# Will this change to a Trainium2 kernel pass its check?

The kernel runs 3 model parts in a row (loftr, citri, dsdec) on the 8 cores of one Trainium2 chip. It is written with Tile and Bass and kept as a source tree under src/, which a build step joins into one file. The check builds it, runs it in the instruction-level simulator with the race detector on, and compares the outputs with a reference. The source before the change passes.

## The change

~~~diff
--- a/src/dsdec/query.py
+++ b/src/dsdec/query.py
@@ -4,7 +4,7 @@
 from src.common.gemm import product
 def project(k, n):
     nc, a = k.nc, k.a
-    q, r, kv = a.f32(1)[:, 0:96], a.f32(2)[0:64, 0:96], a.f32(3)[0:48, 0:72]
+    q, r = a.f32(1)[:, 0:96], a.f32(2)[0:64, 0:96]
     nc.scalar.wait_ge(k.dve, n.dve)
     nc.scalar.activation(out=a.x3q[:], in_=a.x3[:], func=AF.Square).then_inc(k.act, 1)
     stream.wait(nc.tensor, k, WQ)
@@ -19,8 +19,6 @@
     product(k, a.f32(5)[:, 0:48], ((a.ones10[:], a.x3q[:, b, :]) for b in range(8))).then_inc(k.pe, 1)
     product(k, a.f32(0)[0:48, 0:1], ((a.x3q[:, b, :], a.ones10[:, 0:1]) for b in range(8))).then_inc(k.pe, 1)
     heads(r, 128, 64)
-    nc.tensor.wait_ge(k.small.latent, 16)
-    product(k, kv, ((a.x3[:, i % 8, :], a.wkv[:, i, :]) for i in range(16))).then_inc(k.pe, 1)
     for i, (out, src, m) in enumerate(((a.r3[:], a.f32(5)[:, 0:48], 128), (a.r3c[:], a.f32(0)[0:48, 0:1], 48))):
         nc.scalar.wait_ge(k.pe, n.pe + i + 2)
         nc.scalar.activation(out=out, in_=src, func=AF.Ln, bias=a.eps[:m, 1:2]).then_inc(k.act, 1)
@@ -30,12 +28,8 @@
     for pe, (out, src, m) in ((1, (a.qn, q, 128)), (4, (a.qr, r, 64))):
         nc.vector.wait_ge(k.pe, n.pe + pe)
         nc.vector.tensor_tensor(out[:], src.rearrange("p (h t) -> p h t", h=2), spread(a.r3[0:m, :], 1, 2), OP.mult).then_inc(k.dve, 1)
-    return n._replace(pe=n.pe + 5, act=n.act + 5, dve=n.dve + 2)
-def latents(k, n, pe, act, mark):
-    k.nc.scalar.wait_ge(k.act, act)
-    k.nc.scalar.wait_ge(k.pe, pe)
-    k.nc.scalar.activation(out=k.a.kvs[:], in_=k.a.f32(3)[0:48, 0:72], func=AF.Copy, scale=k.a.r3c[:, 0:1]).then_inc(mark, 1)
-def absorb(k, n, q, mark):
+    return n._replace(pe=n.pe + 4, act=n.act + 5, dve=n.dve + 2)
+def absorb(k, n, q, mark, kvs):
     nc, a = k.nc, k.a
     nc.tensor.wait_ge(k.act, q.act)
     nc.tensor.wait_ge(k.dve, q.dve - 1)
@@ -44,14 +38,20 @@
             at = (2 * c + h) * 48
             ins = nc.tensor.matmul(a.f32(5)[:, at:at + 48], a.wukT[:, h, c * 128:c * 128 + 128], a.qn[:, h, :], start=True, stop=True)
     ins.then_inc(k.pe, 1)
+    nc.tensor.wait_ge(k.small.latent, 16)
+    kv = a.f32(3)[0:48, 0:72]
+    product(k, kv, ((a.x3[:, i % 8, :], a.wkv[:, i, :]) for i in range(16))).then_inc(k.pe, 1)
     nc.tensor.wait_ge(k.dve, q.dve)
     nc.tensor.matmul(a.f32(0)[0:64, 0:96], a.turn[:], a.qr[:].rearrange("p h t -> p (h t)"), start=True, stop=True).then_inc(k.pe, 1)
     nc.scalar.wait_ge(k.pe, n.pe + 1)
     qs = a.qs[:].rearrange("p s i b -> p i s b")
     nc.scalar.copy(qs[:, 0:8], a.f32(5)[:, 0:384].rearrange("p (i s b) -> p i s b", i=8, s=8)).then_inc(mark, 1)
-    nc.vector.wait_ge(k.pe, n.pe + 2)
+    nc.scalar.wait_ge(k.act, q.act)
+    nc.scalar.wait_ge(k.pe, n.pe + 2)
+    nc.scalar.activation(out=a.kvs[:], in_=kv, func=AF.Copy, scale=a.r3c[:, 0:1]).then_inc(kvs, 1)
+    nc.vector.wait_ge(k.pe, n.pe + 3)
     nc.vector.tensor_copy(qs[0:64, 8:10], a.f32(0)[0:64, 0:96].rearrange("p (i s b) -> p i s b", i=2, s=8)).then_inc(mark, 1)
-    return n._replace(pe=n.pe + 2)
+    return n._replace(pe=n.pe + 3)
 def scatter(k):
     exchange.broadcast(k.tc, (k.a.kvall[:], k.a.kvs[:], dict(rearrange="R (S b) c -> S b R c")),
                        (k.a.qall[:].rearrange("p r i b -> p r (i b)"), k.a.qs[:].rearrange("p s i b -> p (s i b)"), dict(rearrange="R p (S f) -> S p R f")))
--- a/src/schedule.py
+++ b/src/schedule.py
@@ -122,11 +122,11 @@
         n = w = down.own(k, n, range(5, 8))
         n = gate.forward(k, n)
         n = q = query3.project(k, n)
+        n = query3.absorb(k, n, q, k.mark.qs, k.mark.kvs)
+        k.nc.tensor.wait_ge(k.mark.qs, 2)
+        k.nc.tensor.wait_ge(k.mark.kvs, 1)
         n = h = down.scaled(k, n, w.pe)
-        query3.latents(k, n, q.pe, q.act, k.mark.kvs)
         n = down.received(k, n)
-        n = query3.absorb(k, n, q, k.mark.qs)
-        k.nc.tensor.wait_ge(k.mark.qs, 2)
         n = cache.rotary(k, n, (1, 2, 3))
         n = g = down.gated(k, n, h.act)
         consts.warm(k, 6, 10)
~~~

## Review

The diff moves the latent product and kvs activation into absorb in src/dsdec/query.py and calls absorb before down.scaled in src/schedule.py. From the schedule hunk: what does src/schedule.py lines 85 to 150 place before and after these calls, and which counts are passed on?

~~~text
$ cat -n src/schedule.py | sed -n '80,156p'
80	                return n
81	            k.nc.scalar.wait_ge(k.act, n.act)
82	            k.nc.scalar.nop().then_inc(k.mark.norm3, 1)
83	            k.nc.scalar.preload_act_table_set("gelu_apprx_tanh_and_others")
84	            return out.copy(k, cache.turned(k, n, 2, two), pe[0] + 2, (1, 2))
85	        n = norm2.run(k, n, c, fill)
86	        k.nc.vector.wait_ge(k.dve, n.dve)
87	        k.nc.vector.nop().then_inc(k.mark.h3, 1)
88	        k.nc.scalar.wait_ge(k.act, n.act)
89	        k.nc.scalar.nop().then_inc(k.mark.y0r, 1)
90	        close(k, n, "dense")
91	    k.tc.no_sync_barrier()
92	    return n, pe[3], two
93	def half(k, n, pe, two):
94	    with section(k, "pair", "01237", plan2.PAIR, ("gate", 3, "e2s psend", "45")):
95	        n = vectors.pad(k, n, k.a.wgate)
96	        dve = n.dve
97	        n = cache.copied(k, n, 2, two, pe)
98	        n = up.run(k, n, True, dve)
99	        n = vectors.gains(k, n, k.a.wq3, 0, 384, stream.landed(k, plan3.WQ))
100	        before = n.act
101	        stream.behind(k, 2)
102	        stream.run(k, plan3.LAT[3], [load3.cache(k, 3), load3.cache(k, 4), load3.rotary(k), load2.excite(k)])
103	        load3.latent(k)
104	        n = up.run(k, n, False, free=[before - 3 + b for b in range(4)], between=down.rows(k, n, before))
105	        n = n._replace(pe=n.pe + 1)
106	        n = gate.sums(k, n, k.mark.gate)
107	        m, act = n, n.act
108	        n = down.partial(k, n, range(1), act)
109	        n = gate.squeeze(k, n, k.mark.gate)
110	        n = vectors.gains(k, n, k.a.wkv, 0, 72, (k.small.latent, 16))
111	        n = down.partial(k, n, range(1, 8), act)
112	        close(k, n, "pair")
113	    return n
114	def third(k, n):
115	    a = k.a
116	    with section(k, "gate", "01234567", plan3.GATE, ("kvs", 1, "kvs"), ("qs", 2, "qs y1r")):
117	        stream.behind(k, 3)
118	        stream.run(k, plan3.LAT[5], load3.third(k))
119	        n = down.own(k, n, range(5))
120	        t = cache.turn_keys(k, n, 5)
121	        n = gate.excite(k, t, lambda n: cache.copy_keys(k, n, 5, t.pe))
122	        n = w = down.own(k, n, range(5, 8))
123	        n = gate.forward(k, n)
124	        n = q = query3.project(k, n)
125	        n = h = down.scaled(k, n, w.pe)
126	        query3.latents(k, n, q.pe, q.act, k.mark.kvs)
127	        n = down.received(k, n)
128	        n = query3.absorb(k, n, q, k.mark.qs)
129	        k.nc.tensor.wait_ge(k.mark.qs, 2)
130	        n = cache.rotary(k, n, (1, 2, 3))
131	        n = g = down.gated(k, n, h.act)
132	        consts.warm(k, 6, 10)
133	        n = cache.latents(k, n, 3, ((4, 0, 0), (5, 7, 0), (4, 0, 1)))
134	        n = out2.turn(k, n, g.dve, k.mark.y1r)
135	        consts.warm(k, 1, 14)
136	        close(k, n, "gate")
137	    return n
138	def fourth(k, n):
139	    with section(k, "attend", "01234567", plan3.ATTEND, ("mixs", 1, "mixs")):
140	        stream.behind(k, 4)
141	        stream.run(k, plan3.WUV + 3, load3.fourth(k))
142	        t = latent.turn(k, n)
143	        n = p = scores.pack(k, t)
144	        n = final.blank(k, n)
145	        n = vectors.pad(k, n, k.a.wupg)
146	        n = g = latent.gains(k, n, t.pe)
147	        k.nc.tensor.wait_ge(k.act, p.act)
148	        k.nc.tensor.wait_ge(k.dve, p.dve)
149	        n = scores.past(k, n, 0, range(2))
150	        n = key = latent.sums(k, n)
151	        n = u = scores.past(k, n, 0, range(2, 5))
152	        n = weights.maximum(k, n, 0, u.pe)
153	        n = scores.new(k, n, key.dve)
154	        n = b = weights.bias(k, n, 0)
155	        n = e = weights.powers(k, n, 0, b.dve)
156	        n = v = scores.past(k, n, 1, range(5))
~~~

The schedule lines show down.own, gate.forward, query3.project, down.scaled, latents, down.received and absorb in that order, with h.act later passed to down.gated. From the query3 calls printed: which banks, waits and count offsets do project, latents and absorb use in src/dsdec/query.py?

~~~text
$ cat -n src/dsdec/query.py | sed -n '1,60p'
1	from src.common import exchange, stream
2	from src.common.ops import AF, OP, spread
3	from src.dsdec.plan import WQ
4	from src.common.gemm import product
5	def project(k, n):
6	    nc, a = k.nc, k.a
7	    q, r, kv = a.f32(1)[:, 0:96], a.f32(2)[0:64, 0:96], a.f32(3)[0:48, 0:72]
8	    nc.scalar.wait_ge(k.dve, n.dve)
9	    nc.scalar.activation(out=a.x3q[:], in_=a.x3[:], func=AF.Square).then_inc(k.act, 1)
10	    stream.wait(nc.tensor, k, WQ)
11	    def heads(out, at, m):
12	        for h in range(2):
13	            c = slice(h * 192 + at, h * 192 + at + m)
14	            ready = [[(k.dve, n.dve - 1 + i // 4)] if i in (0, 4) else [] for i in range(16)]
15	            ins = product(k, out[:, h * 48:h * 48 + 48], ((a.wq3[:, i, c], a.x3[:, i % 8, :], *ready[i]) for i in range(16)))
16	        ins.then_inc(k.pe, 1)
17	    heads(q, 0, 128)
18	    nc.tensor.wait_ge(k.act, n.act + 1)
19	    product(k, a.f32(5)[:, 0:48], ((a.ones10[:], a.x3q[:, b, :]) for b in range(8))).then_inc(k.pe, 1)
20	    product(k, a.f32(0)[0:48, 0:1], ((a.x3q[:, b, :], a.ones10[:, 0:1]) for b in range(8))).then_inc(k.pe, 1)
21	    heads(r, 128, 64)
22	    nc.tensor.wait_ge(k.small.latent, 16)
23	    product(k, kv, ((a.x3[:, i % 8, :], a.wkv[:, i, :]) for i in range(16))).then_inc(k.pe, 1)
24	    for i, (out, src, m) in enumerate(((a.r3[:], a.f32(5)[:, 0:48], 128), (a.r3c[:], a.f32(0)[0:48, 0:1], 48))):
25	        nc.scalar.wait_ge(k.pe, n.pe + i + 2)
26	        nc.scalar.activation(out=out, in_=src, func=AF.Ln, bias=a.eps[:m, 1:2]).then_inc(k.act, 1)
27	        nc.scalar.wait_ge(k.act, n.act + 2 * i + 2)
28	        nc.scalar.activation(out=out, in_=out, func=AF.Exp, scale=-0.5).then_inc(k.act, 1)
29	    nc.vector.wait_ge(k.act, n.act + 3)
30	    for pe, (out, src, m) in ((1, (a.qn, q, 128)), (4, (a.qr, r, 64))):
31	        nc.vector.wait_ge(k.pe, n.pe + pe)
32	        nc.vector.tensor_tensor(out[:], src.rearrange("p (h t) -> p h t", h=2), spread(a.r3[0:m, :], 1, 2), OP.mult).then_inc(k.dve, 1)
33	    return n._replace(pe=n.pe + 5, act=n.act + 5, dve=n.dve + 2)
34	def latents(k, n, pe, act, mark):
35	    k.nc.scalar.wait_ge(k.act, act)
36	    k.nc.scalar.wait_ge(k.pe, pe)
37	    k.nc.scalar.activation(out=k.a.kvs[:], in_=k.a.f32(3)[0:48, 0:72], func=AF.Copy, scale=k.a.r3c[:, 0:1]).then_inc(mark, 1)
38	def absorb(k, n, q, mark):
39	    nc, a = k.nc, k.a
40	    nc.tensor.wait_ge(k.act, q.act)
41	    nc.tensor.wait_ge(k.dve, q.dve - 1)
42	    for c in range(4):
43	        for h in range(2):
44	            at = (2 * c + h) * 48
45	            ins = nc.tensor.matmul(a.f32(5)[:, at:at + 48], a.wukT[:, h, c * 128:c * 128 + 128], a.qn[:, h, :], start=True, stop=True)
46	    ins.then_inc(k.pe, 1)
47	    nc.tensor.wait_ge(k.dve, q.dve)
48	    nc.tensor.matmul(a.f32(0)[0:64, 0:96], a.turn[:], a.qr[:].rearrange("p h t -> p (h t)"), start=True, stop=True).then_inc(k.pe, 1)
49	    nc.scalar.wait_ge(k.pe, n.pe + 1)
50	    qs = a.qs[:].rearrange("p s i b -> p i s b")
51	    nc.scalar.copy(qs[:, 0:8], a.f32(5)[:, 0:384].rearrange("p (i s b) -> p i s b", i=8, s=8)).then_inc(mark, 1)
52	    nc.vector.wait_ge(k.pe, n.pe + 2)
53	    nc.vector.tensor_copy(qs[0:64, 8:10], a.f32(0)[0:64, 0:96].rearrange("p (i s b) -> p i s b", i=2, s=8)).then_inc(mark, 1)
54	    return n._replace(pe=n.pe + 2)
55	def scatter(k):
56	    exchange.broadcast(k.tc, (k.a.kvall[:], k.a.kvs[:], dict(rearrange="R (S b) c -> S b R c")),
57	                       (k.a.qall[:].rearrange("p r i b -> p r (i b)"), k.a.qs[:].rearrange("p s i b -> p (s i b)"), dict(rearrange="R p (S f) -> S p R f")))
~~~

In src/dsdec/query.py, project writes f32(0), 1, 2, 3 and 5; absorb overwrites f32(5) and f32(0). Open hazards: PSUM bank sharing with down.scaled and received, count offsets, engine order. From down.scaled: which banks and waits?

~~~text
$ cat -n src/citri/down.py | sed -n '1,80p'
1	from src.citri.config import NEXT, SUM, VEC
2	from src.citri.pair import HALF
3	from src.citri.plan import WDOWN
4	from src.common import stream
5	from src.common.gemm import block, product
6	from src.common.ops import AF, OP
7	W, BANK = 14, 5
8	def begin(k, n):
9	    a = k.a
10	    k.nc.gpsimd.memset(a.pat[:, 0:6], 1.0).then_inc(k.pool, 1)
11	    k.nc.gpsimd.memset(a.pat[:, 6:7], 128.0).then_inc(k.pool, 1)
12	    k.nc.gpsimd.memset(a.pat[:, 7:14], 0.0).then_inc(k.pool, 1)
13	    return n._replace(pool=n.pool + 3)
14	def bias(k):
15	    k.nc.sync.dma_start(out=k.a.brow[0:1, 0:2, :].rearrange("o i c -> o (i c)"), in_=k.ins["citri_b_down0"].rearrange("(o c) -> o c", o=1)).then_inc(k.small.bdown, 16)
16	def rows(k, n, act):
17	    nc, a = k.nc, k.a
18	    out = [a.f32(BANK)[:, o * W:o * W + W] for o in range(8)]
19	    def piece(i):
20	        nc.tensor.wait_ge(k.act, act + i + 1)
21	        for o in range(8):
22	            ins = nc.tensor.matmul(out[o], block(a.wdown, i, o), a.hid2[:, i, :, NEXT.start:SUM + 1:2], start=False, stop=i == 7, skip_group_check=True)
23	        return ins
24	    def between(o):
25	        if o == 0:
26	            stream.wait(nc.tensor, k, WDOWN)
27	            nc.tensor.wait_ge(k.small.bdown, 16)
28	            nc.tensor.wait_ge(k.act, act)
29	            for i in range(8):
30	                nc.tensor.matmul(out[i], a.brow[:, i // 4, i % 4 * 128:i % 4 * 128 + 128], a.pat[:], start=i == 0, stop=False, skip_group_check=True)
31	        elif o > 1:
32	            piece(o - 2)
33	        if o == 7:
34	            piece(6)
35	            piece(7).then_inc(k.pe, 1)
36	    return between
37	def partial(k, n, blocks, act):
38	    nc, a = k.nc, k.a
39	    for i, o in enumerate(blocks):
40	        out = a.f32(o % 4)[:, 0:128]
41	        if o >= 4:
42	            nc.tensor.wait_ge(k.act, act + o - 3)
43	        product(k, out, ((block(a.wdown, i, o), a.hid2[:, i, 1, 0:128]) for i in range(8))).then_inc(k.pe, 1)
44	        at = VEC["b_down"] + o
45	        nc.scalar.wait_ge(k.pe, n.pe + i + 1)
46	        nc.scalar.activation(out=a.psend[:, o, :], in_=out, func=AF.Identity, bias=a.vc2[:, at:at + 1]).then_inc(k.act, 1)
47	    return n._replace(pe=n.pe + len(blocks), act=n.act + len(blocks))
48	def own(k, n, blocks):
49	    for o in blocks:
50	        ins = product(k, k.a.f32(6 + o // 4)[:, o % 4 * 128:o % 4 * 128 + 128], ((block(k.a.wdown, i, o), k.a.hid2[:, i, 0, 0:128]) for i in range(8)))
51	        if o % 4 == 3:
52	            ins.then_inc(k.pe, 1)
53	            n = n._replace(pe=n.pe + 1)
54	    return n
55	def scaled(k, n, pe):
56	    for o in range(8):
57	        k.nc.scalar.wait_ge(k.pe, pe - 1 + o // 4)
58	        k.nc.scalar.mul(k.a.yT[:, o, :], k.a.f32(6 + o // 4)[:, o % 4 * 128:o % 4 * 128 + 128], k.a.gl[:, 2, o:o + 1]).then_inc(k.act, 1)
59	    return n._replace(act=n.act + 8)
60	def received(k, n):
61	    a = k.a
62	    k.nc.vector.wait_ge(k.pair.parts, HALF)
63	    for o in range(8):
64	        k.nc.vector.scalar_tensor_tensor(a.y1T[:, o, :], a.precv[:, o, :], a.gl[:, 2, o:o + 1], a.y0o[:, o % 4, :], OP.mult, OP.add).then_inc(k.dve, 1)
65	    return n._replace(dve=n.dve + 8)
66	def gated(k, n, act):
67	    nc, a = k.nc, k.a
68	    nc.vector.wait_ge(k.act, act)
69	    nc.vector.wait_ge(k.dve, n.dve)
70	    for h in range(2):
71	        s = slice(4 * h, 4 * h + 4)
72	        nc.vector.tensor_tensor(a.y1T[:, s, :], a.y1T[:, s, :], a.yT[:, s, :], OP.add).then_inc(k.dve, 1)
73	    return n._replace(dve=n.dve + 2)
~~~

The lines showed down.scaled reading f32(6) and f32(7) on the scalar engine; formerly it preceded the qs copy that src/schedule.py line 129 waits on, and now it follows. From lines 130, 132 and 133: where do consts.warm, rotary and latents stand, and who names f32(6), f32(7) or mark.kvs?

~~~text
$ grep -rnE 'def (warm|rotary|latents|turn|forward|excite|close|section)\(|f32\([67]|mark\.(kvs|qs)|warm\(|small\.latent' src
src/citri/down.py:50:        ins = product(k, k.a.f32(6 + o // 4)[:, o % 4 * 128:o % 4 * 128 + 128], ((block(k.a.wdown, i, o), k.a.hid2[:, i, 0, 0:128]) for i in range(8)))
src/citri/down.py:58:        k.nc.scalar.mul(k.a.yT[:, o, :], k.a.f32(6 + o // 4)[:, o % 4 * 128:o % 4 * 128 + 128], k.a.gl[:, 2, o:o + 1]).then_inc(k.act, 1)
src/citri/gate.py:29:def excite(k, n, more):
src/citri/gate.py:52:def forward(k, n):
src/citri/load.py:7:def excite(k):
src/citri/out.py:1:def turn(k, n, dve, mark):
src/schedule.py:23:        consts.warm(k, 3, 60)
src/schedule.py:26:        consts.warm(k, 5, 12)
src/schedule.py:54:        consts.warm(k, 5, 38)
src/schedule.py:110:        n = vectors.gains(k, n, k.a.wkv, 0, 72, (k.small.latent, 16))
src/schedule.py:126:        query3.latents(k, n, q.pe, q.act, k.mark.kvs)
src/schedule.py:128:        n = query3.absorb(k, n, q, k.mark.qs)
src/schedule.py:129:        k.nc.tensor.wait_ge(k.mark.qs, 2)
src/schedule.py:132:        consts.warm(k, 6, 10)
src/schedule.py:135:        consts.warm(k, 1, 14)
src/schedule.py:157:        consts.warm(k, 7, 16)
src/schedule.py:163:        consts.warm(k, 7, 8)
src/schedule.py:170:        consts.warm(k, 7, 6)
src/schedule.py:173:        consts.warm(k, 3, 24)
src/schedule.py:210:        consts.warm(k, 3, 32)
src/schedule.py:219:        consts.warm(k, 6, 24)
src/schedule.py:230:        consts.warm(k, 1, 30)
src/common/sections.py:2:def section(k, name, banks, names, *ready):
src/common/sections.py:7:def close(k, n, name):
src/common/consts.py:22:def warm(k, bank, count):
src/common/consts.py:41:def turn(k, n, rows, count, bank, out):
src/common/transposes.py:1:def turn(k, bank, pieces):
src/loftr/norm.py:46:    consts.warm(k, 3, 24)
src/loftr/norm.py:50:    consts.warm(k, 3, 8)
src/loftr/mlp.py:14:    consts.warm(k, 1, 6)
src/loftr/mlp.py:23:    consts.warm(k, 1, 16)
src/loftr/out.py:5:def turn(k, n):
src/dsdec/latent.py:5:def turn(k, n):
src/dsdec/query.py:22:    nc.tensor.wait_ge(k.small.latent, 16)
src/dsdec/query.py:34:def latents(k, n, pe, act, mark):
src/dsdec/vectors.py:12:def turn(k, n):
src/dsdec/weights.py:13:def turn(k, n, t, dve):
src/dsdec/cache.py:30:def latents(k, n, first, banks):
src/dsdec/cache.py:33:def rotary(k, n, banks):
src/dsdec/load.py:9:def rotary(k):
(41 lines in all)
~~~

The grep listed consts.warm at src/common/consts.py line 22, rotary at src/dsdec/cache.py line 33, and warm(k, 6, 10) at src/schedule.py line 132. The hazard is an overwrite of f32(6) before scaled reads it. From line 22: does warm write PSUM bank 6, and does it wait on anything first?

~~~text
$ cat -n src/common/consts.py | sed -n '15,55p'
15	    nc.gpsimd.wait_ge(k.pool, n.pool + 1)
16	    nc.gpsimd.affine_select(out=a.ident[:], in_=a.ident[:], compare_op=OP.not_equal, fill=1.0, base=0, pattern=[[-1, 128]], channel_multiplier=1).then_inc(k.pool, 1)
17	    return n._replace(dve=n.dve + 8, pool=n.pool + 2)
18	def means(k, n):
19	    for t, v in ((k.a.ones10[:], 1 / 1024), (k.a.ones11[:], 1 / 2048)):
20	        k.nc.vector.memset(t, v).then_inc(k.dve, 1)
21	    return n._replace(dve=n.dve + 2)
22	def warm(k, bank, count):
23	    for i in range(count):
24	        k.nc.tensor.matmul(k.a.f32(bank)[:, 0:128], k.a.ones5[:], k.a.ones5[:], start=True, stop=True)
25	def edges(k, engine, pid):
26	    table = np.ones((8, 128, 4), np.float32)
27	    own = np.zeros(256, np.float32)
28	    for first, count, before, after in ROWS:
29	        own[first + before:first + count - after] = 1
30	    table[:, :, 0], table[:, :, 1] = own[:128], own[128:]
31	    table[0, :, 2] = 0
32	    table[7, :, 3] = 0
33	    masks = k.nc.inline_tensor(table, name="masks")
34	    engine.dma_start(out=k.a.edge[:], in_=masks[bass.ds(pid, 1), :, :].rearrange("o p f -> (o p) f")).then_inc(k.small.edge, 16)
35	def rows(engine, sem, tile, vectors):
36	    at = 0
37	    for v in vectors:
38	        flat = v.rearrange("(r c) -> r c", c=128) if len(v.shape) == 1 else v.rearrange("j (b c) -> (j b) c", c=128)
39	        engine.dma_start(out=tile[at:at + flat.shape[0], :], in_=flat).then_inc(sem, 16)
40	        at += flat.shape[0]
41	def turn(k, n, rows, count, bank, out):
42	    nc, a = k.nc, k.a
43	    transposes.turn(k, bank, ((rows[0:count, :], 0),)).then_inc(k.pe, 1)
44	    nc.scalar.wait_ge(k.pe, n.pe + 1)
45	    nc.scalar.activation(out=out, in_=a.bf(bank)[:, 0:count], func=AF.Copy).then_inc(k.act, 1)
46	    return n._replace(pe=n.pe + 1, act=n.act + 1)
~~~

The grep gave src/dsdec/cache.py for rotary at line 33 and latents at line 30. Which banks do they write, and do their tensor-engine waits name a count that would prove scaled finished with f32(6) and f32(7)?

~~~text
$ cat -n src/dsdec/cache.py | sed -n '1,55p'
1	from src.common import stream
2	from src.dsdec.plan import LAT, ROT, WUK
3	from src.common import transposes
4	def turn_keys(k, n, bank):
5	    stream.wait(k.nc.tensor, k, WUK)
6	    transposes.turn(k, bank, ((k.a.wuk[:, c, h, :], h * 512 + c * 128) for h in range(2) for c in range(4))).then_inc(k.pe, 1)
7	    return n._replace(pe=n.pe + 1)
8	def copy_keys(k, n, bank, pe):
9	    k.nc.vector.wait_ge(k.pe, pe)
10	    k.nc.vector.tensor_copy(k.a.wukT[:].rearrange("p h c -> p (h c)"), k.a.bf(bank)).then_inc(k.dve, 1)
11	    return n._replace(dve=n.dve + 1)
12	def turned(k, n, first, banks):
13	    for i, (*pair, act, dve) in enumerate(banks):
14	        for h in range(2):
15	            k.nc.tensor.wait_ge(*((k.dve, dve) if h else (k.act, act)))
16	            if h == 0:
17	                stream.wait(k.nc.tensor, k, LAT[first + i])
18	            cols = [slice(128 * (2 * h + c), 128 * (2 * h + c) + 128) for c in range(2)]
19	            transposes.turn(k, pair[h], ((k.a.lat[first + i][:, j, cols[c]], c * 512 + j * 128) for c in range(2) for j in range(4))).then_inc(k.pe, 1)
20	    return n._replace(pe=n.pe + 2 * len(banks))
21	def copied(k, n, first, banks, pe, alone=False):
22	    nc = k.nc
23	    act, dve = (nc.scalar, nc.scalar.copy, k.act), (nc.vector, nc.vector.tensor_copy, k.dve)
24	    for i, (*pair, _, _) in enumerate(banks):
25	        for h, (engine, copy, sem) in enumerate((dve if alone else act, dve)):
26	            engine.wait_ge(k.pe, pe + 2 * i + h + 1)
27	            copy(k.a.latT[first + i][:, 2 * h:2 * h + 2, :].rearrange("p c s -> p (c s)"), k.a.bf(pair[h])).then_inc(sem, 1)
28	    m = len(banks)
29	    return n._replace(act=n.act + (0 if alone else m), dve=n.dve + (2 * m if alone else m))
30	def latents(k, n, first, banks):
31	    banks = [(x, y, n.act + left, n.dve + left) for x, y, left in banks]
32	    return copied(k, turned(k, n, first, banks), first, banks, n.pe)
33	def rotary(k, n, banks):
34	    nc, a = k.nc, k.a
35	    stream.wait(nc.tensor, k, ROT)
36	    for i in range(3):
37	        bank = a.bf(banks[i])
38	        transposes.turn(k, banks[i], ((a.rot[:, 2 * i + b, j, :], b * 512 + j * 128) for b in range(2) for j in range(4))).then_inc(k.pe, 1)
39	        engine, copy, sem = ((nc.scalar, nc.scalar.copy, k.act) if i == 1 else (nc.vector, nc.vector.tensor_copy, k.dve))
40	        engine.wait_ge(k.pe, n.pe + i + 1)
41	        copy(a.rotT[:, 2 * i:2 * i + 2, :].rearrange("p b s -> p (b s)"), bank[0:64, :]).then_inc(sem, 1)
42	    return n._replace(pe=n.pe + 3, act=n.act + 1, dve=n.dve + 2)
~~~

warm (lines 22 to 24) issues matmuls into the given bank with no wait, and rotary (33 to 42) waits on ROT for the tensor engine and turns banks 1, 2, 3. So bank 6 has no shown guard after the change. From section, called at schedule line 116: does src/common/sections.py insert any ordering or mark behaviour of its own?

~~~text
$ cat -n src/common/sections.py | sed -n '1,50p'
1	CLOSERS = 4
2	def section(k, name, banks, names, *ready):
3	    done = {(getattr(k.fin, name), CLOSERS): k.a.pick(names, banks)} | {(getattr(k.mark, m), value): k.a.pick(*what) for m, value, *what in ready}
4	    return k.tc.tile_critical(name=name, done=done)
5	def solo(k, mark, *tensors):
6	    return k.tc.tile_critical(name=mark, done={(getattr(k.mark, mark), 1): list(tensors)})
7	def close(k, n, name):
8	    for engine, sem, count in ((k.nc.tensor, k.pe, n.pe), (k.nc.scalar, k.act, n.act), (k.nc.vector, k.dve, n.dve), (k.nc.gpsimd, k.pool, n.pool)):
9	        engine.wait_ge(sem, count)
10	        engine.nop().then_inc(getattr(k.fin, name), 1)
~~~

Two hazards stand: bank 6 overwritten by warm, and the ROT semaphore as the remaining wait ahead of it on the tensor engine; the qs write also lost the pair.parts wait ahead of it on the vector engine. From rotary and absorb: where are rot and ROT, f32, qs, kvs and qall defined, filled and placed?

~~~text
$ grep -rnE '\bROT\b|a\.rot\b|"(qs|kvs|qall|kvall|rot|precv)"|\b(qs|kvs|qall|kvall|precv)=|def (f32|bf|wait|run|behind|landed)\(|pair\.parts' src
src/citri/down.py:62:    k.nc.vector.wait_ge(k.pair.parts, HALF)
src/citri/norm.py:4:def run(k, n, pe, fill):
src/citri/conv.py:24:def run(k, n, ready):
src/citri/up.py:7:def run(k, n, own, dve=0, free=(), between=None):
src/citri/pair.py:11:        exchange.to_partner(k, ((k.pair.credit, HALF), (k.act, n.act)), k.a.precv[:], k.a.psend[:], k.pair.parts)
src/schedule.py:40:    def wait(n):
src/schedule.py:116:    with section(k, "gate", "01234567", plan3.GATE, ("kvs", 1, "kvs"), ("qs", 2, "qs y1r")):
src/schedule.py:176:def run(k):
src/schedule.py:191:    pair.parts(k, n)
src/common/arena.py:31:    ("hid2", [128, 8, 2, 132], BF), ("pat", [128, 14], BF), ("precv", [128, 8, 128], BF), ("yT", [128, 8, 128], BF), ("ysb", [128, 8], BF),
src/common/arena.py:37:    ("qn", [128, 2, 48], BF), ("qr", [64, 2, 48], BF), ("qs", [128, 8, 10, 6], BF), ("qall", [128, 8, 10, 6], BF), ("qpad", [128, 5, 6, 32], BF),
src/common/arena.py:38:    ("kvs", [48, 72], BF), ("kvall", [6, 8, 72], BF), ("latn", [6, 512], BF), ("lsq", [128, 24], BF), ("newg", [128, 4, 6], F32), ("lrs", [128, 6], F32), ("krt", [64, 6], BF),
src/common/arena.py:60:       ("rot", [128, 6, 4, 64], BF),
src/common/arena.py:101:    def f32(self, i):
src/common/arena.py:103:    def bf(self, i):
src/common/stream.py:2:def run(k, first, loads):
src/common/stream.py:10:def landed(k, i):
src/common/stream.py:12:def wait(engine, k, i):
src/common/stream.py:18:def behind(k, i):
src/common/rows.py:21:def landed(k, every, far, count, own, mark):
src/loftr/norm.py:40:def run(k, n):
src/loftr/oproj.py:4:def run(k, n):
src/dsdec/plan.py:1:LAT, WUK, WQ, ROT, WUV, WO, WGATE, WUP, WDOWN = (4, 10, 11, 13, 14, 17), 9, 12, 15, 18, 22, 23, 24, 25
src/dsdec/cache.py:2:from src.dsdec.plan import LAT, ROT, WUK
src/dsdec/cache.py:35:    stream.wait(nc.tensor, k, ROT)
src/dsdec/cache.py:38:        transposes.turn(k, banks[i], ((a.rot[:, 2 * i + b, j, :], b * 512 + j * 128) for b in range(2) for j in range(4))).then_inc(k.pe, 1)
src/dsdec/load.py:10:    return k.a.rot[:], k.ins["dsdec_rot_past"].rearrange("b (p j) c -> p b j c", p=128), ()
~~~

section passes marks as done conditions for picked tiles, and close waits on final counts; section's own lines issue no wait, and close has the tensor engine wait for its own k.pe count, at the end of the gate section and after warm. The grep placed f32 at src/common/arena.py line 101 and the tile lists at lines 31 to 60. From there: is f32(6) one fixed PSUM bank, and do qs, kvs or qall share bytes with other tiles?

~~~text
$ cat -n src/common/arena.py | sed -n '27,106p'
27	KEEP = [("y0c", [128, 4, 182], BF), ("y0o", [128, 4, 128], BF), ("y0r", [128, 2, 512], BF)]
28	ACT2 = [
29	    ("ub", [128, 8, 128], BF), ("c2", [128, 8, 128], BF), ("c2q", [128, 8, 128], BF), ("mu2", [128, 128], F32), ("rs3", [128, 128], F32),
30	    ("h3", [128, 8, 129], BF), ("gb2", [128, 8], F32), ("h3p", [128, 8, 129], BF),
31	    ("hid2", [128, 8, 2, 132], BF), ("pat", [128, 14], BF), ("precv", [128, 8, 128], BF), ("yT", [128, 8, 128], BF), ("ysb", [128, 8], BF),
32	    ("e2s", [128, 121], BF), ("e2r", [128, 8, 121], BF), ("sq", [128, 4], F32), ("sqb", [128, 1], BF), ("gl", [128, 3, 8], F32),
33	    ("y1T", [128, 8, 128], BF), ("y1r", [128, 1024], BF),
34	]
35	ACT3 = [
36	    ("x3f", [128, 8, 48], F32), ("x3", [128, 8, 48], BF), ("x3q", [128, 8, 48], BF), ("r3", [128, 48], F32), ("r3c", [48, 1], F32),
37	    ("qn", [128, 2, 48], BF), ("qr", [64, 2, 48], BF), ("qs", [128, 8, 10, 6], BF), ("qall", [128, 8, 10, 6], BF), ("qpad", [128, 5, 6, 32], BF),
38	    ("kvs", [48, 72], BF), ("kvall", [6, 8, 72], BF), ("latn", [6, 512], BF), ("lsq", [128, 24], BF), ("newg", [128, 4, 6], F32), ("lrs", [128, 6], F32), ("krt", [64, 6], BF),
39	    ("newT", [128, 5, 6], BF), ("P", [96, 2, 512], BF), ("smx", [96, 2, 6], F32), ("sown", [96, 2, 3], F32), ("snew", [96, 2], F32), ("dg", [96, 2, 96], BF), ("PT", [128, 2, 4, 96], BF), ("pn", [96, 2, 6], BF), ("PTn", [6, 2, 96], BF), ("ctxT", [128, 4, 96], BF),
40	    ("y2T", [128, 16, 48], BF), *((f"y2r{q}", [48, 512], BF) for q in range(4)), ("rotT", [64, 6, 512], BF),
41	]
42	PSEND = [("psend", [128, 8, 128], BF)]
43	ACT3B = [
44	    ("mixs", [128, 16, 6], BF), ("mixall", [128, 8, 96], BF), ("os", [128, 2, 48], BF), ("oall", [128, 8, 96], BF),
45	    ("xn", [128, 16, 48], F32), ("xnq", [128, 16, 48], BF), ("xg2", [128, 16, 48], BF), ("r4", [128, 48], F32),
46	    ("gt", [128, 3, 48], F32), ("tt", [128, 3, 48], F32), ("ut", [128, 3, 48], F32), ("hid3", [128, 3, 48], BF), ("fs", [128, 96], BF),
47	]
48	W1 = [("wk", [128, 4, 512], BF), ("wv", [128, 4, 512], BF), ("wq", [128, 4, 512], BF), ("wo", [128, 4, 512], BF)]
49	W1B = [("wdown", [128, 8, 1024], BF)]
50	W1C = [("wupg", [128, 16, 384], BF)]
51	W2 = [("wmup", [128, 4, 1024], BF), ("wmdown", [128, 8, 512], BF)]
52	W2B = [("wgate", [128, 16, 384], BF), ("hidall", [128, 8, 144], BF), ("fall", [128, 8, 96], BF)]
53	W3 = [("wup", [128, 8, 1024], BF)]
54	W3B = [(f"wuv{b}", [128, 2048], BF) for b in range(4)]
55	W4 = [(f"latT{b}", [128, 4, 512], BF) for b in range(3)]
56	DIAG = [("diag", [128, 8, 11, 128], BF)]
57	DIAGB = [*((f"latT{b}", [128, 4, 512], BF) for b in range(3, 6)), ("wo3", [128, 16, 256], BF)]
58	LATE = [("wdown3", [128, 24, 256], BF)]
59	OWN = [("wq3", [128, 16, 384], BF), ("wsq", [128, 8, 128], BF), ("wex", [128, 1024], BF), *((f"lat{b}", [128, 4, 512], BF) for b in range(6)),
60	       ("rot", [128, 6, 4, 64], BF),
61	       ("wkv", [128, 16, 72], BF), ("wuk", [128, 4, 2, 128], BF), ("wukT", [128, 2, 512], BF)]
62	def plan():
63	    spots, marks = {}, {}
64	    def put(mark, base, items, room=None):
65	        got, end = lay(base, *items)
66	        assert room is None or end <= base + room, (mark, end - base, room)
67	        spots.update(got)
68	        marks[mark] = end
69	        return end
70	    a = put("const", BASE, CONST)
71	    b = max(put("act1", a, ACT1), put("act3", a, ACT3))
72	    c = put("keep", b, KEEP)
73	    d = put("act2", c, ACT2)
74	    put("psend", spots["c2"][0], PSEND, 2048)
75	    put("act3b", c, ACT3B, 12832)
76	    e = put("w1", d, W1)
77	    put("w1b", d, W1B, e - d)
78	    put("w1c", d, W1C, e - d)
79	    f = put("w2", e, W2)
80	    put("w2b", e, W2B, f - e)
81	    h = put("w3", f, W3)
82	    put("w3b", f, W3B, h - f)
83	    f = put("w4", h, W4)
84	    g = put("diag", f, DIAG)
85	    put("diagb", f, DIAGB, g - f)
86	    put("own", g, OWN)
87	    put("late", g, LATE, 12288)
88	    return spots, marks
89	class Arena:
90	    def __init__(self, nc):
91	        spots, marks = plan()
92	        0 and print({k: v - BASE for k, v in marks.items()}, "room", END - BASE)
93	        self.slab = nc.alloc_sbuf_tensor("slab", [128, (END - BASE) // 2 - 64], BF)
94	        for name, (offset, shape, dtype) in spots.items():
95	            setattr(self, name, nc.alloc_sbuf_tensor_at(name, shape, dtype, offset=offset))
96	        self.lat, self.latT, self.wuv = ([getattr(self, f"{name}{b}") for b in range(count)] for name, count in (("lat", 6), ("latT", 6), ("wuv", 4)))
97	        self.y2r = [getattr(self, f"y2r{q}") for q in range(4)]
98	        self.bank = [nc.alloc_psum_tensor(f"bank{i}", [128, 512], F32) for i in range(BANKS)]
99	    def pick(self, names, banks=""):
100	        return [getattr(self, n)[:] for n in names.split()] + [self.bank[int(b)][:] for b in banks]
101	    def f32(self, i):
102	        return self.bank[i][:]
103	    def bf(self, i):
104	        return self.bank[i][:].bitcast(BF)
~~~

The same grep placed stream.wait at src/common/stream.py line 12, run at line 2 and behind at line 18. Rotary's wait on ROT stands ahead of warm on the tensor engine. From those lines: is any scalar-engine count of the gate section tied to the transfer that stream.wait watches?

~~~text
$ cat -n src/common/stream.py | sed -n '1,28p'
1	from src.common.kernel import RING
2	def run(k, first, loads):
3	    sp = k.nc.sync
4	    for i, (out, src, credits) in enumerate(loads, first):
5	        if i >= RING:
6	            sp.wait_ge(k.ring[i % RING], 16 * (i // RING))
7	        for sem, value in credits:
8	            sp.wait_ge(sem, value)
9	        sp.dma_start(out=out, in_=src).then_inc(k.ring[i % RING], 16)
10	def landed(k, i):
11	    return k.ring[i % RING], 16 * (i // RING + 1)
12	def wait(engine, k, i):
13	    engine.wait_ge(*landed(k, i))
14	def release(k):
15	    k.tc.no_sync_barrier()
16	    k.nc.gpsimd.nop().then_inc(k.go, 1)
17	    k.tc.no_sync_barrier()
18	def behind(k, i):
19	    k.nc.sync.wait_ge(k.go, i)
~~~

bank6 is one fixed PSUM tensor (src/common/arena.py lines 98 to 102), qs, kvs and qall lie in the ACT3 list, and stream.wait watches ring counts; rot carries no credits in src/dsdec/load.py line 10. From the bank 6 overwrite: does the race detector judge PSUM accesses across engines by ordering or by simulated time?

~~~text
$ grep -rnE 'race.?detect|data race|happens.?before|vector clock' docs
(library or docs, not printed)
~~~

Rotary calls transposes.turn before warm(k, 6, 10) on the tensor engine, and the grep placed that function at src/common/transposes.py line 1. One last guard could stand there: does turn wait on any scalar-engine count or mark that would prove scaled finished with bank 6?

~~~text
$ cat -n src/common/transposes.py | sed -n '1,20p'
1	def turn(k, bank, pieces):
2	    for src, at in pieces:
3	        n, m = src.shape
4	        ins = k.nc.tensor.transpose(k.a.bf(bank)[0:m, at:at + n], src, k.a.ident[0:n, 0:n])
5	    return ins
~~~

transposes.turn holds no wait, so the ROT ring count is the one tensor-engine wait that rotary itself issues. The docs grep pointed to docs/trainium-docs/memories/02-psum.md line 206: unordered accesses by two engines to one bank and quadrant are reported as a conflict. One remaining question is whether the check reports bank 6, read by scaled and overwritten by warm.

## Verdict

1. The change issues absorb before down.scaled, so the scalar engine makes the qs copy and the kvs activation before scaled's eight multiplications.
2. scaled reads f32(6) for o = 0 to 3 and f32(7) for o = 4 to 7 (src/citri/down.py 56-58).
3. Before, the qs copy followed scaled on the scalar engine, and the tensor engine waited for mark.qs at 2 (src/schedule.py 129). That wait also covered those reads.
4. Now the waits on mark.qs and mark.kvs both precede scaled. The one tensor-engine wait in rotary is for the ROT ring (src/dsdec/cache.py 35-38), transposes.turn has no wait, and warm(k, 6, 10) writes bank 6 without one (src/common/consts.py 22-24). gated waits for h.act on the vector engine, not on the tensor engine. Nothing orders the overwrite after the reads of f32(6): this fires.
5. Bank 7 is closed: latents writes it after a dve count that follows gated, which waited for h.act (cache.py 15, 31; down.py 68).
6. Counts agree: project gives 4 pe, absorb 3, and the waits at n.pe + 1, + 2, + 3 match the issue order. Bank 3 is closed by the new kvs wait before rotary; banks 0 and 5 keep the q.act wait.
7. The vector engine's part of the qs write no longer follows its wait on pair.parts. Arrival of the earlier broadcast in qall was not traced; it stays open with lower weight.
8. The unguarded bank 6 weighs most: data race.

Forecast: data race.

## The check

~~~text
tile_stack_loftr_citri_dsdec.py: 49 modules, 1683 lines
E   concourse.bass_interp.WorkerRaceCondition: Worker process crashed during simulation: 1 (exit code 1), 2 (exit code 1), 3 (exit code 1), 4 (exit code 1), 5 (exit code 1), 6 (exit code 1), 7 (exit code 1), 8 (exit code 1)
E   Worker 1 raised bass_rust.PsumBankConflict: PSUM bank conflict (core 0): PE WRITE(bank6) and the earlier Activation READ(bank6) both use PSUM bank 6, partitions 0-31, and nothing orders them: the earlier instruction is Activation instruction #103 and engine PE is only synchronized with Activation instructions through #99. Two engines may not access one 2048-byte PSUM bank within the same 32-partition quadrant at the same time, reads included and whether or not their bytes overlap (here partitions 0-127 on Activation and 0-127 on PE): the bank is one single-ported RAM per partition and the hardware does not arbitrate. On trn2 the NEFF runs to completion and NRT reports TRAINIUM_NC_ERROR_TYPE_PSUM_COLLISION (NRT_EXEC_COMPLETED_WITH_ERR, code 1004), a colliding read can return corrupted data and a colliding Activation or DVE write is mostly dropped; measured for every pairing of a PE write, an Activation read or write and a DVE read or write in one block, clean across quadrants and across banks. Order the two with a semaphore wait, or put them on different banks. (neuron-cc's schedu
E   Prior Instruction I-3563 : ACT Activation wait:S[at_pe]>=76 out=[dt.bfloat16@timed_kernel/yT_185_set+384:[[1024, 128], [1, 128]]] in=[dt.float32@bank6_set+384:[[512, 128], [1, 128]], 0, dt.float32@timed_kernel/gl_191_set+19:[[24, 128], [1, 1]], 0] func=ActivationFunctionType.Identity  update:S[at_act]++1 layer=timed_kernel
E   Current Instruction I-3616 :  PE Matmult out=[dt.float32@bank6_set:[[512, 128], [1, 128]]] in=[dt.bfloat16@timed_kernel/ones5_95_set:[[128, 128], [1, 128]], dt.bfloat16@timed_kernel/ones5_95_set:[[128, 128], [1, 128]]] start_tensor_calc=True stop_tensor_calc=True tile_size=(128, 128) tile_position=(0, 0)  layer=timed_kernel
E   Prior READ AP: PhysicalAccessPattern(ap=[[512, 128], [1, 128]], offset=384, dtype=dt.float32, dynamic_ap_info=None, memref='bank6', memsetref='bank6_set', shape_register=None, bass_ap=None)
E   Current WRITE AP: PhysicalAccessPattern(ap=[[512, 128], [1, 128]], offset=0, dtype=dt.float32, dynamic_ap_info=None, memref='bank6', memsetref='bank6_set', shape_register=None, bass_ap=None)
E   Prior Instruction Traceback:
E     File "test_sim_stack_loftr_citri_dsdec.py", line 1161, in test_tile_stack_loftr_citri_dsdec
E       _rtest()
E     File "test_sim_stack_loftr_citri_dsdec.py", line 867, in test_tile_stack_loftr_citri_dsdec
E       _ret = tile_stack_loftr_citri_dsdec_kernel(tc, ins, outs)
E     File "src/main.py:9, in tile_stack_loftr_citri_dsdec_kernel
E       schedule__run(common_kernel__Kernel(tc, ins, outs))
E     File "src/schedule.py:192, in schedule__run
E       n = schedule__third(k, n)
E     File "src/schedule.py:128, in schedule__third
E       n = h = citri_down__scaled(k, n, w.pe)
E     File "src/citri/down.py:58, in citri_down__scaled
E       k.nc.scalar.mul(k.a.yT[:, o, :], k.a.f32(6 + o // 4)[:, o % 4 * 128:o % 4 * 128 + 128], k.a.gl[:, 2, o:o + 1]).then_inc(k.act, 1)
E   Current Instruction Traceback:
E     File "test_sim_stack_loftr_citri_dsdec.py", line 1161, in test_tile_stack_loftr_citri_dsdec
E       _rtest()
E     File "test_sim_stack_loftr_citri_dsdec.py", line 867, in test_tile_stack_loftr_citri_dsdec
E       _ret = tile_stack_loftr_citri_dsdec_kernel(tc, ins, outs)
E     File "src/main.py:9, in tile_stack_loftr_citri_dsdec_kernel
E       schedule__run(common_kernel__Kernel(tc, ins, outs))
E     File "src/schedule.py:192, in schedule__run
E       n = schedule__third(k, n)
E     File "src/schedule.py:132, in schedule__third
E       common_consts__warm(k, 6, 10)
E     File "src/common/consts.py:24, in common_consts__warm
E       k.nc.tensor.matmul(k.a.f32(bank)[:, 0:128], k.a.ones5[:], k.a.ones5[:], start=True, stop=True)
E   (The other workers' errors are in this exception's `raised`, and on stderr.)
1 failed
~~~

## Finding the cause

The message answered the bank 6 question: warm's write at src/schedule.py line 132 and scaled's read at src/citri/down.py line 58 are unordered, with the tensor engine synchronized only through scalar instruction 99. From section's qs mark, also tied to y1r: what does third in src/schedule.py do with y1r after warm?

~~~text
$ cat -n src/schedule.py | sed -n '114,193p'
114	def third(k, n):
115	    a = k.a
116	    with section(k, "gate", "01234567", plan3.GATE, ("kvs", 1, "kvs"), ("qs", 2, "qs y1r")):
117	        stream.behind(k, 3)
118	        stream.run(k, plan3.LAT[5], load3.third(k))
119	        n = down.own(k, n, range(5))
120	        t = cache.turn_keys(k, n, 5)
121	        n = gate.excite(k, t, lambda n: cache.copy_keys(k, n, 5, t.pe))
122	        n = w = down.own(k, n, range(5, 8))
123	        n = gate.forward(k, n)
124	        n = q = query3.project(k, n)
125	        n = query3.absorb(k, n, q, k.mark.qs, k.mark.kvs)
126	        k.nc.tensor.wait_ge(k.mark.qs, 2)
127	        k.nc.tensor.wait_ge(k.mark.kvs, 1)
128	        n = h = down.scaled(k, n, w.pe)
129	        n = down.received(k, n)
130	        n = cache.rotary(k, n, (1, 2, 3))
131	        n = g = down.gated(k, n, h.act)
132	        consts.warm(k, 6, 10)
133	        n = cache.latents(k, n, 3, ((4, 0, 0), (5, 7, 0), (4, 0, 1)))
134	        n = out2.turn(k, n, g.dve, k.mark.y1r)
135	        consts.warm(k, 1, 14)
136	        close(k, n, "gate")
137	    return n
138	def fourth(k, n):
139	    with section(k, "attend", "01234567", plan3.ATTEND, ("mixs", 1, "mixs")):
140	        stream.behind(k, 4)
141	        stream.run(k, plan3.WUV + 3, load3.fourth(k))
142	        t = latent.turn(k, n)
143	        n = p = scores.pack(k, t)
144	        n = final.blank(k, n)
145	        n = vectors.pad(k, n, k.a.wupg)
146	        n = g = latent.gains(k, n, t.pe)
147	        k.nc.tensor.wait_ge(k.act, p.act)
148	        k.nc.tensor.wait_ge(k.dve, p.dve)
149	        n = scores.past(k, n, 0, range(2))
150	        n = key = latent.sums(k, n)
151	        n = u = scores.past(k, n, 0, range(2, 5))
152	        n = weights.maximum(k, n, 0, u.pe)
153	        n = scores.new(k, n, key.dve)
154	        n = b = weights.bias(k, n, 0)
155	        n = e = weights.powers(k, n, 0, b.dve)
156	        n = v = scores.past(k, n, 1, range(5))
157	        consts.warm(k, 7, 16)
158	        n = f = weights.factors(k, n, 0, e.act)
159	        n = c = weights.turn(k, n, 0, f.dve)
160	        n = weights.maximum(k, n, 1, v.pe)
161	        n = b = weights.bias(k, n, 1)
162	        n = x = latent.back(k, n, key.dve)
163	        consts.warm(k, 7, 8)
164	        n = e = weights.powers(k, n, 1, b.dve)
165	        n = context.context(k, n, 0, (0, 1), ((k.act, c.act), (k.dve, x.dve)))
166	        n = f = weights.factors(k, n, 1, e.act)
167	        n = c = weights.turn(k, n, 1, f.dve)
168	        n = context.context(k, n, 0, (2, 3), ())
169	        n = context.context(k, n, 1, range(4), ((k.dve, c.dve),))
170	        consts.warm(k, 7, 6)
171	        n = context.copies(k, n, n.pe)
172	        n = context.mix(k, n, k.mark.mixs)
173	        consts.warm(k, 3, 24)
174	        close(k, n, "attend")
175	    return n
176	def run(k):
177	    a = k.a
178	    n = first(k)
179	    state.gather(k)
180	    stream.release(k)
181	    n, *two = second(k, n)
182	    pair.norm(k, lambda arm: rows.arm_sends(k, arm, out.places(k, k.y0), k.far.y0, k.sent.y0, ((k.mark.y0r, 1),)), k.y0[:, :], a.y0r[:])
183	    stream.release(k)
184	    with solo(k, "keep0", k.y0[:, :], a.y0r[:]):
185	        rows.keep(k, out.places(k, k.y0), k.own.y0, (k.mark.y0r, 1))
186	        k.nc.sync.nop().then_inc(k.mark.keep0, 1)
187	    k.tc.no_sync_barrier()
188	    n = half(k, n, *two)
189	    gate.gather(k)
190	    stream.release(k)
191	    pair.parts(k, n)
192	    n = third(k, n)
193	    with solo(k, "y0", k.y0[:, :]):
~~~

third hands g.dve and mark.y1r to out2.turn after warm, and the grep placed a turn at src/citri/out.py line 1. A cure by bank or by wait must fit what runs next on the tensor engine: which banks does that turn write, and behind which waits?

~~~text
$ cat -n src/citri/out.py | sed -n '1,35p'
1	def turn(k, n, dve, mark):
2	    nc, a = k.nc, k.a
3	    for b in range(8):
4	        nc.tensor.wait_ge(k.dve, dve - 1 + b // 4)
5	        ins = nc.tensor.transpose(a.bf(6)[:, b * 128:b * 128 + 128], a.y1T[:, b, :], a.ident[:])
6	    ins.then_inc(k.pe, 1)
7	    nc.scalar.wait_ge(k.pe, n.pe + 1)
8	    nc.scalar.copy(a.y1r[:], a.bf(6)).then_inc(mark, 1)
9	    return n._replace(pe=n.pe + 1)
10	def places(k, every):
11	    return [[(every[96 + 116 * r:212 + 116 * r, :], k.a.y1r[0:116, :]), (every[12 * r:12 * r + 12, :], k.a.y1r[116:128, :])] for r in range(8)]
~~~

absorb now makes the qs copy ahead of down.received's wait on pair.parts, so scatter may start earlier than before, a hazard left open above. From scatter's call in src/dsdec/query.py line 56: does src/common/exchange.py hold receivers of a broadcast by credits or by a handshake of its own?

~~~text
$ grep -rnE . src/common/exchange.py
1:from src.common.cores import CHIP_ARMS, engines, target
2:EVERY = [list(range(8))]
3:def broadcast(tc, *moves):
4:    with tc.collective(replica_groups=EVERY, shared_outs=[dst for dst, _, _ in moves], sems=len(moves)) as cc:
5:        incs = [cc.remote_dma_broadcast_einops(dst, src, remote_sem=recv, **pattern) for (dst, src, pattern), recv in zip(moves, cc.sems)]
6:        for (dst, _, _), recv, inc in zip(moves, cc.sems, incs):
7:            cc.wait_inc(recv, inc, acquire=[dst])
8:        return cc.last_trigger
9:GATHER = dict(repeat="R p f -> S p R f")
10:def to_partner(k, ready, dst, src, there, credit=None, more=None):
11:    pool = k.nc.gpsimd
12:    for arm in pool.switch_core_id(n=CHIP_ARMS):
13:        other = target(arm, arm.logical % 8 ^ 1)
14:        assert engines(arm, arm.logical % 8 ^ 1) == 16
15:        for sem, value in ready:
16:            pool.wait_ge(sem, value)
17:        pool.remote_dma(dst, src, remote_sem=there, local_sem=k.sent.pair, **other)
18:        if credit:
19:            pool.remote_sem_update(remote_sem=credit, local_sem=k.sent.pair, **other)
20:        if more:
21:            more(arm)
~~~

out.turn writes bank 6 behind gated's counts (g.dve - 1, then g.dve), and its call at src/schedule.py line 134 follows gated at line 131, so that later use is ordered; exchange.broadcast goes through Tile's collective, whose handling of receivers was not read. Bank 0 has its last reader covered by mark.qs at 2 before warm. Does warming bank 0 clear the reported conflict?

The detector names the tensor engine's write to bank6 from warm(k, 6, 10) (src/schedule.py 132) and the scalar engine's earlier read in scaled (src/citri/down.py 58). Scalar instruction 103 reads columns from 384, so it is o = 3; the tensor engine is synchronized only through 99. Before the change, scaled came ahead of the qs copy on the scalar engine, so the wait on mark.qs covered its reads. The change moved absorb and the mark.qs wait ahead of scaled and added a mark.kvs wait there, and rotary, turn and warm add no tensor-engine wait on a scalar count. The patch warms bank 0, whose last reader, the vector copy to qs, gives one of the two mark.qs increments that the tensor engine has waited for; the r3c read of bank 0 is covered by the q.act wait.

~~~diff
--- a/src/schedule.py
+++ b/src/schedule.py
@@ -129,7 +129,7 @@
         n = down.received(k, n)
         n = cache.rotary(k, n, (1, 2, 3))
         n = g = down.gated(k, n, h.act)
-        consts.warm(k, 6, 10)
+        consts.warm(k, 0, 10)
         n = cache.latents(k, n, 3, ((4, 0, 0), (5, 7, 0), (4, 0, 1)))
         n = out2.turn(k, n, g.dve, k.mark.y1r)
         consts.warm(k, 1, 14)
~~~

The check likely passes: bank 6 is next written by out.turn behind gated's count, bank 7 by latents behind the scalar count, and bank 0 is free once mark.qs reaches 2. The earlier scatter remains the part not fully read.

~~~text
tile_stack_loftr_citri_dsdec.py: 49 modules, 1683 lines
Relative error of output 0 in the simulator: 2.717e-03
Relative error of output 1 in the simulator: 4.004e-03
Relative error of output 2 in the simulator: 4.572e-03
1 passed
~~~

## Why

Before the change, down.scaled preceded absorb's qs copy on the scalar engine, so the tensor engine's wait for mark.qs at 2 also covered scaled's reads of banks 6 and 7. The change put absorb, the mark.qs wait and a new mark.kvs wait ahead of scaled. No tensor-engine wait between scaled and warm(k, 6, 10) then covered those reads. The failing run raised PsumBankConflict between warm's write and the read at src/citri/down.py line 58; the run that only moved this warm to bank 0 passed.

In these runs, the warm call right after down.gated held where the tensor engine had waited for mark.qs increments made by, or after, the earlier reads of its bank on the reading engines, and failed where scaled's reads came after the awaited increments.

Read before the verdict: src/schedule.py:80-156, src/dsdec/query.py:1-60, src/citri/down.py:1-80, src/common/consts.py:15-55, src/dsdec/cache.py:1-55, src/common/sections.py:1-50, src/common/arena.py:27-106, src/common/stream.py:1-28, src/common/transposes.py:1-20.
